# Will this change to a Trainium2 kernel pass its check?

The kernel runs 3 model parts in a row (swinl, fnetl, tinyllama) on the 8 cores of one Trainium2 chip. It is written with Tile and Bass and kept as a source tree under src/, which a build step joins into one file. The check builds it, runs it in the instruction-level simulator with the race detector on, and compares the outputs with a reference. The source before the change passes.

## The change

~~~diff
--- a/src/fnetl/plan.py
+++ b/src/fnetl/plan.py
@@ -25,6 +25,7 @@
     ("t1", "w_dft", 11776, [128, 3, 128], F32),
     ("xTo", "w_dft", 31104, [128, 3, 128], BF16),
     ("xT", "w_dft", 19456, [128, 3, 8, 128], BF16),
-    *((f"y1g{a}", "out", 12288 + 2048 * a, [128, 1024], BF16) for a in range(3)),
+    ("y1g", "out", 12288, [128, 2, 1024], BF16),
+    ("z_rows", "out", 16384, [128, 1024], BF16),
 ]
 
--- a/src/fnetl/tokens.py
+++ b/src/fnetl/tokens.py
@@ -78,6 +78,6 @@
     k.give([done], bank)
     k.exchange.send(name, t["xT"][:, a], t["xTo"][:, a, :], done, repeat="R p f -> S p R f")
 def send_rows(k, a, *after):
-    dst = k.t[f"y1g{a}"][:].rearrange("p (h c) -> p h c", h=8)
+    dst = (k.t["z_rows"][:] if a == 2 else k.t["y1g"][:, a, :]).rearrange("p (h c) -> p h c", h=8)
     k.exchange.send(f"y1g{a}", dst, k.t["y1o"][:, a, :], k.at[f"y1o{a}"], *after, repeat="R (h b) c -> S (R b) h c", sizes={"h": 8})
 
--- a/src/schedule.py
+++ b/src/schedule.py
@@ -44,7 +44,7 @@
         k.stream.add(loads)
     nc.scalar.preload_act_table(ACT.Exp)
     swinl_loads.small(k)
-    k.stream.until("w_q1")
+    k.stream.until("w_k1")
     swinl_loads.tables(k, k.sp_side, 1, 2)
     k.stream.until("w_v1")
     swinl_loads.small_late(k)
@@ -64,8 +64,8 @@
     consts.small(k, fnetl_config.EPS)
     k.rank_pool = nc.gpsimd.partition_id()
 def second_loads(k):
-    k.stream.until("w_o", k.at["s3"])
-    swinl_loads.block(k, k.rank_pool, k.at["s3"])
+    k.stream.until("w_o", k.at["s2"])
+    swinl_loads.block(k, k.rank_pool, k.at["s2"])
     fnetl_loads.channels(k, "cos_d", k.pool_side, k.rank_pool)
 def swinl(k):
     nc = k.nc
@@ -131,7 +131,7 @@
         tokens.add(k, f"yf{a}", a, 2 + a)
     mlp.down(k, "d", 0, 0, (k.act, k.act))
     warm(k, 2, 7, hot(k))
-    k.stream.pieces(4, k.at["xT2"])
+    k.stream.pieces(5, k.at["xT2"])
     tokens.first(k, (0, 1), (2, 3), (lambda: fnetl_mlp.up(k, 2, 3, (4, 5, 0, 1)), tokens.nothing))
     fnetl_mlp.down(k, 2, 2, 4, both)
     fnetl_mlp.send(k, 2)
@@ -153,37 +153,38 @@
     ln_mid.send(k, "e")
     fnetl_mlp.up(k, 0, 2, (2, 3))
     mlp.finish(k, "d", 0, ((32, 64), (64, 80)), k.at["y0c0"], k.at["y0c1"])
+    fnetl_mlp.down(k, 0, 0, 4, (k.act, k.act))
     inputs.scale(k, 6)
+    fnetl_mlp.send(k, 0)
     mlp.send_rows(k, k.at["y0d1"])
-    fnetl_mlp.down(k, 0, 0, 4, (k.act, k.act))
 def tinyllama(k):
     inputs.transposed(k)
-    fnetl_mlp.send(k, 0)
     gate_up.matmuls(k, range(8))
     fnetl_mlp.down(k, 1, 0, 6, (k.act, k.act))
     fnetl_mlp.send(k, 1)
     k.pool.wait(k.at["y0c1"])
     down.pad(k)
     mlp.up(k, "e", (2, 3, 6))
-    gate_up.matmuls(k, range(8, 16), (0,))
+    gate_up.matmuls(k, range(8, 12))
     for i in range(2):
         mlp.down(k, "e", i, (2, 6)[i], (k.act, k.act))
         mlp.send(k, "e", i)
+    tokens.send_rows(k, 2)
+    gate_up.matmuls(k, range(12, 16), (0,))
     gate_up.silu(k, 0)
-    tokens.send_rows(k, 2)
+    gate_up.matmuls(k, range(12, 16), (1,))
+    gate_up.silu(k, 1)
     for a in range(2):
         tokens.begin_second(k, a, 2 + a)
         tokens.add(k, f"red2_{a}", a, 2 + a)
-    tokens.second(k, (0, 1), (2, 3), (lambda: gate_up.matmuls(k, range(8, 12), (1,)), lambda: gate_up.matmuls(k, range(12, 16), (1,))))
+    gate_up.transpose(k, 0, 4)
+    tokens.second(k, (0, 1), (2, 3), (lambda: down.first_half(k), tokens.nothing))
     for a in range(2):
         tokens.send_rows(k, a)
-    gate_up.silu(k, 1)
-    gate_up.transpose(k, 0)
-    mlp.finish(k, "e", 6, ((0, 32),))
+    gate_up.transpose(k, 1, 5)
+    down.second_half(k)
+    mlp.finish(k, "e", 2, ((0, 32),))
     mlp.send_last_rows(k, k.at["y0e1"])
-    down.first_half(k)
-    gate_up.transpose(k, 1)
-    down.second_half(k)
     k.rank, k.rank_act = k.nc.sync.partition_id(), k.nc.scalar.partition_id()
     down.finish(k)
 
--- a/src/stores.py
+++ b/src/stores.py
@@ -1,19 +1,21 @@
 ARRIVALS = {
     "y0g": ("y0ng", "y0ng_own"),
     "y0ge": ("y0e",),
-    **{f"y1g{a}": (f"y1g{a}",) for a in range(3)},
+    "z_rows": ("y1g2",),
+    "y1g": ("y1g0", "y1g1"),
     **{f"y2g{n}": (f"y2_{n}",) for n in range(4)},
 }
 def arrivals(k):
     return {name: [k.at[m] for m in marks] for name, marks in ARRIVALS.items()}
 def run(k, outs):
     t, (y0, y1, y2) = k.t, outs
-    rows = y0.rearrange("(g r b) c -> g b r c", r=8, b=16)
-    parts = [(rows[g], t["y0g"][16 * g : 16 * g + 16]) for g in range(2, 8)]
-    parts += [(y1[128 * a : 128 * a + 128, :], t[f"y1g{a}"][:]) for a in (2, 0, 1)]
-    parts += [(rows[g], t["y0ge"][16 * g : 16 * g + 16]) for g in range(2)]
-    for out, src in parts:
-        k.nc.sync.dma_start(out=out, in_=src, cond=k.rank == 0)
+    for out, rows in (
+        (y0[256:, :].rearrange("(g p) c -> p g c", p=128), t["y0g"][:]),
+        (y1[256:, :], t["z_rows"][:]),
+        (y1[:256, :].rearrange("(a p) c -> p a c", p=128), t["y1g"][:]),
+        (y0[:256, :].rearrange("(g p) c -> p g c", p=128), t["y0ge"][:]),
+    ):
+        k.nc.sync.dma_start(out=out, in_=rows, cond=k.rank == 0)
     for n in range(4):
         queue, rank = ((k.nc.sync, k.rank), (k.nc.scalar, k.rank_act))[n % 2]
         queue.dma_start(out=y2[:, 512 * n : 512 * n + 512], in_=t[f"y2g{n}"][32:, :], cond=rank == 0)
--- a/src/swinl/attention.py
+++ b/src/swinl/attention.py
@@ -97,6 +97,7 @@
     qkv.v_out(k, 0, 6, dve)
     qkv.keys_out(k, 1, 7)
     scores(k, 2)
+    loads()
     row_max(k, 2)
     exp(k, 1)
     transpose(k, 0, 0)
@@ -106,7 +107,6 @@
     qkv.q_out(k, 2, 7, act)
     exp(k, 2)
     scores(k, 3)
-    loads()
     row_max(k, 3)
     qkv.keys(k, 2, 6)
     qkv.keys_out(k, 2, 6)
--- a/src/swinl/mlp.py
+++ b/src/swinl/mlp.py
@@ -91,7 +91,8 @@
         k.at[f"y0c{n}"] = copy(k, k.act, t["y0"][64:128, 384 * n : 384 * n + 384], out[64:128, :])
         k.give([k.at[f"y0c{n}"]], b0 + n)
 def send_rows(k, *after):
-    to_rank0(k, "y0ng", lambda r: [(k.t["y0g"][32:128, r, :], k.t["y0"][32:128, :])], *after)
+    rows = lambda r: [(k.t["y0g"][16 * r : 16 * r + 16, g - 2, :], k.t["y0"][16 * g : 16 * g + 16, :]) for g in range(2, 8)]
+    to_rank0(k, "y0ng", rows, *after)
 def send_last_rows(k, *after):
-    k.exchange.send("y0e", k.t["y0ge"][:], k.t["y0"][:32, :], *after, repeat="R p c -> S p R c")
+    k.exchange.send("y0e", k.t["y0ge"][:], k.t["y0"][:32, :], *after, repeat="R (g b) c -> S (R b) g c", sizes={"g": 2})
 
--- a/src/swinl/plan.py
+++ b/src/swinl/plan.py
@@ -51,7 +51,7 @@
     ("hide", "x2", 21856, [128, 3, 2, 128], BF16),
     ("parte", "w_dft", 27648, [128, 2, 768], BF16),
     ("x1c", "w_o", 0, [128, 768], BF16),
-    ("y0g", "out", 0, [128, 8, 768], BF16),
-    ("y0ge", "w_mlp2", 0, [32, 8, 768], BF16),
+    ("y0g", "out", 0, [128, 6, 768], BF16),
+    ("y0ge", "out", 9216, [128, 2, 768], BF16),
 ]
 
--- a/src/tinyllama/down.py
+++ b/src/tinyllama/down.py
@@ -41,7 +41,7 @@
         done = copy(k, lane, t["y2"][rows, :], y[rows, :])
         k.exchange.send(f"y2g_{n}", t[f"y2g{n}"][32:, :], t["y2"][32 * n : 32 * n + 12, :], done, repeat="R b f -> S (R b) f")
     for n in range(4):
-        got, z = t[f"y2g{n}"][:], t["y1g2"][:, 512 * (n % 2) : 512 * (n % 2) + 512]
+        got, z = t[f"y2g{n}"][:], t["z_rows"][:, 512 * (n % 2) : 512 * (n % 2) + 512]
         k.dve.wait(k.at[f"y2g_{n}"], k.at["y2g_zero"], k.at["y1g2"])
         k.at[f"y2_{n}"] = k.dve.mark(nc.vector.tensor_tensor(out=got, in0=got, in1=z, op=OP.add))
 
--- a/src/tinyllama/gate_up.py
+++ b/src/tinyllama/gate_up.py
@@ -26,10 +26,9 @@
     k.dve.then(nc.vector.scalar_tensor_tensor(out=gated, in0=th, scalar=1.0, in1=g, op0=OP.add, op1=OP.mult))
     k.at[f"hid3_{c}"] = k.dve.mark(nc.vector.scalar_tensor_tensor(out=t["hid3"][:, lo:hi], in0=u, scalar=t["rms"][:, 1:2], in1=gated, op0=OP.mult, op1=OP.mult))
     k.give([k.at[f"hid3_{c}"]], *BANKS[c])
-def transpose(k, c):
+def transpose(k, c, b):
     nc, t = k.nc, k.t
     lo, hi = CHUNKS[c]
-    b = 2 + c
     k.take(b)
     k.pe.wait(k.at[f"hid3_{c}"])
     pt = k.arena.bank(b, dtype=BF16)[:, :384].rearrange("p (k c) -> p k c", c=128)
~~~

## Review

The change moves output tiles, PE bank use, DMA order and stream marks. Which files make up src/, and what are they named?

~~~text
$ wc -l src/*
    1 src/NAME
  206 src/build.py
   37 src/common/arena.py
   62 src/common/consts.py
   12 src/common/exchange.py
   26 src/common/gather.py
   38 src/common/kernel.py
   22 src/common/lanes.py
   19 src/common/norm.py
   47 src/common/stream.py
    3 src/common/types.py
    4 src/common/warm.py
    4 src/fnetl/config.py
   65 src/fnetl/fourier.py
   16 src/fnetl/loads.py
   39 src/fnetl/mlp.py
   29 src/fnetl/plan.py
   30 src/fnetl/tables.py
   82 src/fnetl/tokens.py
    6 src/main.py
  188 src/schedule.py
   23 src/shards.py
   19 src/stores.py
  147 src/swinl/attention.py
    9 src/swinl/config.py
   50 src/swinl/ln_in.py
   59 src/swinl/ln_mid.py
   38 src/swinl/loads.py
   26 src/swinl/mix.py
   96 src/swinl/mlp.py
   25 src/swinl/oproj.py
   56 src/swinl/plan.py
   49 src/swinl/qkv.py
    3 src/tinyllama/config.py
   46 src/tinyllama/down.py
   47 src/tinyllama/gate_up.py
   41 src/tinyllama/inputs.py
   14 src/tinyllama/loads.py
   21 src/tinyllama/plan.py
 1705 total
~~~

The listing shows 1705 lines in total, with the order of work in src/schedule.py (188 lines). In which order do the phases issue their instructions?

~~~text
$ cat -n src/schedule.py | sed -n '1,80p'
1	from src import stores
2	from src.common import consts
3	from src.common.kernel import Kernel
4	from src.common.types import ACT
5	from src.common.warm import warm
6	from src.fnetl import config as fnetl_config
7	from src.fnetl import fourier
8	from src.fnetl import loads as fnetl_loads
9	from src.fnetl import mlp as fnetl_mlp
10	from src.fnetl import plan as fnetl_plan
11	from src.fnetl import tables, tokens
12	from src.swinl import attention, ln_in, ln_mid
13	from src.swinl import loads as swinl_loads
14	from src.swinl import mix, mlp, oproj
15	from src.swinl import plan as swinl_plan
16	from src.tinyllama import down, gate_up, inputs
17	from src.tinyllama import loads as tiny_loads
18	from src.tinyllama import plan as tiny_plan
19	def run(tc, ins, outs):
20	    k = Kernel(tc, ins)
21	    for plan in (consts.PLAN, swinl_plan.PLAN, fnetl_plan.PLAN, tiny_plan.PLAN):
22	        k.put(plan)
23	    done = {}
24	    with tc.tile_critical(name="stack", done=done):
25	        start(k)
26	        swinl(k)
27	        fnetl(k)
28	        tinyllama(k)
29	        k.close(done, stores.arrivals(k))
30	    stores.run(k, outs)
31	def hot(k, name="w_up1"):
32	    return k.t[name][:].rearrange("p k c -> p (k c)")[:, :512]
33	def start(k):
34	    nc, t = k.nc, k.t
35	    for loads in (
36	        swinl_loads.stream(k),
37	        swinl_loads.stream_out(k),
38	        fnetl_loads.stream_tables(k),
39	        swinl_loads.stream_mlp(k),
40	        fnetl_loads.stream(k),
41	        tiny_loads.stream_gate_up(k),
42	        tiny_loads.stream_down(k),
43	    ):
44	        k.stream.add(loads)
45	    nc.scalar.preload_act_table(ACT.Exp)
46	    swinl_loads.small(k)
47	    k.stream.until("w_q1")
48	    swinl_loads.tables(k, k.sp_side, 1, 2)
49	    k.stream.until("w_v1")
50	    swinl_loads.small_late(k)
51	    fnetl_loads.small(k)
52	    tiny_loads.small(k)
53	    consts.first(k)
54	    k.pe.wait(k.at["ident"])
55	    warm(k, 46, 7, t["ident"], 128)
56	    ln_in.normalize(k)
57	    ln_in.columns(k)
58	    warm(k, 8, 7, t["ident"], 128)
59	    consts.reversal(k)
60	    k.at["v_ones"] = k.pool.mark(nc.gpsimd.memset(t["v"][:, :, :, 32:33], 1.0))
61	    nc.gpsimd.remote_dma_hostgen_rebase()
62	    ln_in.transposed(k)
63	    consts.windows(k)
64	    consts.small(k, fnetl_config.EPS)
65	    k.rank_pool = nc.gpsimd.partition_id()
66	def second_loads(k):
67	    k.stream.until("w_o", k.at["s3"])
68	    swinl_loads.block(k, k.rank_pool, k.at["s3"])
69	    fnetl_loads.channels(k, "cos_d", k.pool_side, k.rank_pool)
70	def swinl(k):
71	    nc = k.nc
72	    attention.run(k, lambda: second_loads(k))
73	    k.exchange.send("x_got", k.t["x_got"][:], k.t["x_own"][:], k.at["x_own"], rearrange="R (S b) f -> S (R b) f")
74	    nc.scalar.preload_act_table(ACT.Gelu_apprx_tanh)
75	    fnetl_loads.channels(k, "sin_d", k.pool_side, k.rank_pool)
76	    k.stream.pieces(6, k.at["mix_got2"])
77	    consts.one_hot(k, 7)
78	    tables.spread(k, 2)
79	    consts.mean8(k, 3)
80	    inputs.gain(k, 7)
~~~

The order of phases after line 80 is not yet known. What do lines 81 to 160 of src/schedule.py issue around the moved stream pieces and sends?

~~~text
$ cat -n src/schedule.py | sed -n '81,160p'
81	    oproj.begin(k)
82	    warm(k, 10, 6, hot(k, "w_v"))
83	    mix.transpose(k, 0, 4)
84	    ln_in.more_columns(k)
85	    mix.transpose(k, 1, 5)
86	    oproj.add(k, 0)
87	    mix.transpose(k, 2, 3)
88	    oproj.add(k, 1)
89	    oproj.residual(k)
90	    oproj.add(k, 2)
91	    warm(k, 4, 7, hot(k, "w_v"))
92	    ln_mid.normalize(k)
93	    ln_mid.transposed(k)
94	    ln_mid.send(k, "c")
95	    ln_mid.to_channels(k)
96	    warm(k, 6, 7, hot(k, "w_v"))
97	    tables.transpose(k, (2, 3, 6))
98	    ln_mid.send(k, "d", k.at["h2cg"])
99	    k.stream.pieces(3, k.at["h2cg"], k.at["x1_1"], *(k.at[f"mix_got{m}_sent"] for m in range(3)))
100	    k.pe.wait(k.at["w_up1"])
101	    warm(k, 8, 7, hot(k))
102	    mlp.up(k, "c", (4, 5, 6))
103	    mlp.down_channels(k, (0, 1, 7))
104	    fourier.begin(k)
105	    mlp.up(k, "d", (4, 5, 6))
106	    warm(k, 6, 0, hot(k))
107	def fnetl(k):
108	    t, both = k.t, (k.dve, k.act)
109	    for i in range(3):
110	        fourier.add(k, i)
111	    warm(k, 2, 0, hot(k))
112	    fourier.send_rows(k)
113	    k.stream.pieces(2, k.at["redc2"])
114	    fourier.positions(k, 2, 1, 7, k.dve)
115	    warm(k, 2, 0, hot(k))
116	    fourier.channels(k, 2, 0, both)
117	    fourier.send(k, 2)
118	    fourier.positions(k, 0, 2, 2, k.dve)
119	    for a in range(2):
120	        fourier.channels(k, a, (4, 0)[a], both)
121	        fourier.send(k, a)
122	    warm(k, 5, 7, hot(k))
123	    tokens.begin_first(k, 2, 6)
124	    tokens.add(k, "yf2", 2, 6)
125	    tokens.first(k, (2,), (6,), (lambda: tokens.begin_first(k, 0, 2), lambda: tokens.begin_first(k, 1, 3)))
126	    k.stream.pieces(3, k.at["yf2"])
127	    tokens.send_transposed(k, "xT2", t["x1hi"][:, 2, :], 2, k.at["x1hi2"], 7, k.dve)
128	    tokens.low_part(k, 2)
129	    for a in range(2):
130	        warm(k, 2, 7, hot(k))
131	        tokens.add(k, f"yf{a}", a, 2 + a)
132	    mlp.down(k, "d", 0, 0, (k.act, k.act))
133	    warm(k, 2, 7, hot(k))
134	    k.stream.pieces(4, k.at["xT2"])
135	    tokens.first(k, (0, 1), (2, 3), (lambda: fnetl_mlp.up(k, 2, 3, (4, 5, 0, 1)), tokens.nothing))
136	    fnetl_mlp.down(k, 2, 2, 4, both)
137	    fnetl_mlp.send(k, 2)
138	    for a in range(2):
139	        tokens.send_transposed(k, f"xT{a}", t["x1hi"][:, a, :], a, k.at[f"x1hi{a}"], (7, 6)[a], k.dve)
140	    for a in range(2):
141	        tokens.low_part(k, a)
142	    k.stream.pieces(3, k.at["red2_2"])
143	    tokens.begin_second(k, 2, 6)
144	    for i in (1, 2):
145	        mlp.down(k, "d", i, (0, 4)[i % 2], (k.act, k.act))
146	    warm(k, 8, 7, hot(k))
147	    tokens.add(k, "red2_2", 2, 6)
148	    for i in range(3):
149	        mlp.send(k, "d", i, k.at["red2_2"])
150	    tokens.second(k, (2,), (6,), (tokens.nothing, lambda: mlp.critical_rows(k, 2)))
151	    tokens.send_transposed(k, "z", t["y1o"][:, 2, :], 2, k.at["y1o2"], 7, k.dve)
152	    k.stream.until("w_dn3_3", k.at["z"])
153	    ln_mid.send(k, "e")
154	    fnetl_mlp.up(k, 0, 2, (2, 3))
155	    mlp.finish(k, "d", 0, ((32, 64), (64, 80)), k.at["y0c0"], k.at["y0c1"])
156	    inputs.scale(k, 6)
157	    mlp.send_rows(k, k.at["y0d1"])
158	    fnetl_mlp.down(k, 0, 0, 4, (k.act, k.act))
159	def tinyllama(k):
160	    inputs.transposed(k)
~~~

src/schedule.py line 134 shows 4 pieces behind xT2, which the change makes 5. Which banks does src/tinyllama/gate_up.py take and give, as the change splits its matmuls and moves the silu and transposes?

~~~text
$ cat -n src/tinyllama/gate_up.py | sed -n '1,47p'
1	from src.common.types import ACT, BF16, OP
2	from src.tinyllama.config import CHUNKS
3	from src.tinyllama.inputs import ORDER
4	BANKS = ((0, 1), (4, 5))
5	def matmuls(k, tiles, chunks=(0, 1)):
6	    nc, t = k.nc, k.t
7	    for c in chunks:
8	        if tiles[0] == 0:
9	            k.take(*BANKS[c])
10	    for i in tiles:
11	        kt = ORDER[i]
12	        k.pe.wait(k.at[f"hT3_{kt}"], k.at[f"w_gate{kt // 4}"], k.at[f"w_up3{kt // 4}"])
13	        for c in chunks:
14	            lo, hi = CHUNKS[c]
15	            for b, w in zip(BANKS[c], ("w_gate", "w_up3")):
16	                inst = nc.tensor.matmul(k.arena.bank(b)[:, : hi - lo], lhsT=t["hT3"][:, kt, :], rhs=t[w][:, kt, lo:hi], start=i == 0, stop=i == 15)
17	            if i == 15:
18	                k.at[f"gu{c}"] = k.pe.mark(inst)
19	def silu(k, c):
20	    nc, t = k.nc, k.t
21	    lo, hi = CHUNKS[c]
22	    g, u = (k.arena.bank(b)[:, : hi - lo] for b in BANKS[c])
23	    th, gated = t["th"][:, lo:hi], t["gated"][:, lo:hi]
24	    k.act.wait(k.at[f"gu{c}"], k.at["rms"])
25	    k.dve.wait(k.act.mark(nc.scalar.activation(th, g, ACT.Tanh, scale=t["rms"][:, 0:1])), k.at["rms"])
26	    k.dve.then(nc.vector.scalar_tensor_tensor(out=gated, in0=th, scalar=1.0, in1=g, op0=OP.add, op1=OP.mult))
27	    k.at[f"hid3_{c}"] = k.dve.mark(nc.vector.scalar_tensor_tensor(out=t["hid3"][:, lo:hi], in0=u, scalar=t["rms"][:, 1:2], in1=gated, op0=OP.mult, op1=OP.mult))
28	    k.give([k.at[f"hid3_{c}"]], *BANKS[c])
29	def transpose(k, c):
30	    nc, t = k.nc, k.t
31	    lo, hi = CHUNKS[c]
32	    b = 2 + c
33	    k.take(b)
34	    k.pe.wait(k.at[f"hid3_{c}"])
35	    pt = k.arena.bank(b, dtype=BF16)[:, :384].rearrange("p (k c) -> p k c", c=128)
36	    for j in range(3):
37	        at = lo + 128 * j
38	        w = min(128, hi - at)
39	        inst = nc.tensor.transpose(pt[:w, j, :], t["hid3"][:, at : at + w], t["ident"][:])
40	    k.act.wait(k.pe.mark(inst))
41	    if c == 0:
42	        done = k.act.mark(nc.scalar.copy(t["hidT3"][:, :3, :], pt))
43	    else:
44	        nc.scalar.copy(t["hidT3"][:, 3:5, :], pt[:, :2, :])
45	        done = k.act.mark(nc.scalar.copy(t["hidT3"][:64, 5, :], pt[:64, 2, :]))
46	    k.at[f"hidT3_{c}"] = done
47	    k.give([done], b)
~~~

gate_up.matmuls uses banks 0, 1 for chunk 0 and 4, 5 for chunk 1, given back in silu; matmuls with tile 0 takes them. The stream pieces counts change in src/schedule.py line 134. How do until and pieces in src/common/stream.py count loads and attach waits?

~~~text
$ cat -n src/common/stream.py | sed -n '1,47p'
1	RING = 3
2	HEAD = 11
3	PIECE = 4096
4	class Stream:
5	    def __init__(self, k):
6	        self.k, self.n, self.queue, self.begun = k, 0, [], []
7	        self.ring = [k.tc.alloc_semaphore(f"load_{i}") for i in range(RING + HEAD)]
8	    def add(self, loads):
9	        for name, dst, src in loads:
10	            rows = dst.shape[1] if len(dst.shape) == 3 else 1
11	            step = rows
12	            while step > 1 and 2 * step * dst.shape[-1] > PIECE:
13	                step = -(-step // 2)
14	            for lo in range(0, rows, step):
15	                hi = min(lo + step, rows)
16	                part = (dst, src) if rows == 1 else (dst[:, lo:hi, :], src[:, lo:hi, :])
17	                self.queue.append((name if hi == rows else None, *part))
18	    def until(self, last, *after):
19	        self.k.sp.wait(*after)
20	        while self.issue() != last:
21	            pass
22	    def pieces(self, n, *after):
23	        self.k.sp.wait(*after)
24	        for _ in range(n):
25	            self.issue()
26	    def issue(self):
27	        k = self.k
28	        name, dst, src = self.queue.pop(0)
29	        i, turn = (RING + self.n, 0) if self.n < HEAD else ((self.n - HEAD) % RING, (self.n - HEAD) // RING)
30	        self.n += 1
31	        if turn:
32	            k.sp.wait((self.ring[i], 16 * turn))
33	        k.nc.sync.dma_start(out=dst, in_=src).then_inc(self.ring[i], 16)
34	        self.begun.append((self.ring[i], 16 * (turn + 1)))
35	        if name:
36	            k.at[name], self.begun = self.begun, []
37	        return name
38	class Side:
39	    def __init__(self, k, lane, name):
40	        self.k, self.lane, self.name, self.n = k, lane, name, 0
41	    def load(self, parts, *after):
42	        sem = self.k.tc.alloc_semaphore(f"{self.name}_{self.n}")
43	        self.n += 1
44	        self.lane.wait(*after)
45	        for dst, src in parts:
46	            self.lane.e.dma_start(out=dst, in_=src).then_inc(sem, 16)
47	        return sem, 16 * len(parts)
~~~

until pops the queue to a name; the ring has 3 semaphores after 11 single ones, and each reuse waits for the preceding turn. The places of the tiles in zones decide the sharing of bytes. Which tiles does src/swinl/plan.py put in zones out, w_mlp2, w_dft, w_in and w_o, and at what offsets?

~~~text
$ cat -n src/swinl/plan.py | sed -n '1,56p'
1	from src.common.types import BF16, F32
2	PLAN = [
3	    ("w_q", "w_in", 0, [128, 6, 384], BF16),
4	    ("w_k", "w_in", 4608, [128, 6, 384], BF16),
5	    ("w_v", "w_in", 9216, [128, 6, 384], BF16),
6	    ("vtab", "w_in", 13824, [128, 3, 480], BF16),
7	    ("w_o", "w_o", 0, [128, 6, 768], BF16),
8	    ("w_up1", "w_mlp1", 0, [128, 6, 384], BF16),
9	    ("w_dn1", "w_mlp1", 4608, [128, 3, 768], BF16),
10	    ("colb", "const", 1152, [128, 48], BF16),
11	    ("rows", "const", 1248, [6, 128], BF16),
12	    ("cols", "const", 1504, [128, 60], F32),
13	    ("b_o", "const", 1760, [1, 768], BF16),
14	    ("b_dn1", "const", 3296, [1, 768], BF16),
15	    ("st1", "const", 4832, [128, 2, 12], F32),
16	    ("mv1", "const", 4928, [128, 2, 4], F32),
17	    ("mx", "const", 4960, [128, 6, 4], F32),
18	    ("rs", "const", 5056, [128, 3, 8], F32),
19	    ("st2", "const", 5152, [128, 12], F32),
20	    ("mv2", "const", 5216, [128, 4], F32),
21	    ("xw", "w_in", 16704, [128, 2, 768], BF16),
22	    ("p", "w_in", 19776, [128, 2, 4, 256], BF16),
23	    ("xn", "w_l3", 0, [128, 2, 768], BF16),
24	    ("hT", "w_l3", 3072, [128, 6, 256], BF16),
25	    ("qT", "w_l3", 6144, [128, 3, 256], BF16),
26	    ("kT", "w_l3", 7680, [128, 3, 256], BF16),
27	    ("v", "w_l3", 9216, [128, 2, 12, 33], BF16),
28	    ("pT", "w_l3", 25088, [128, 4, 8, 128], BF16),
29	    ("mix", "w_l3", 14912, [128, 3, 2, 128], BF16),
30	    ("mix_got", "w_l3", 17984, [128, 3, 2, 128], BF16),
31	    ("mixT", "w_l3", 19520, [128, 2, 3, 4, 32], BF16),
32	    ("x_own", "w_l3", 33280, [128, 768], BF16),
33	    ("x_got", "w_l3", 21056, [128, 768], BF16),
34	    ("b_v", "w_l3", 24128, [1, 384], BF16),
35	    ("x1", "x2", 0, [128, 768], F32),
36	    ("xn2", "x2", 3072, [128, 768], BF16),
37	    ("y0", "x2", 4608, [128, 768], BF16),
38	    ("h2c", "x2", 6144, [128, 6, 48], BF16),
39	    ("h2d", "x2", 6720, [128, 6, 48], BF16),
40	    ("h2e", "x2", 7296, [128, 6, 32], BF16),
41	    ("h2cg", "w_l3", 45056, [128, 8, 6, 48], BF16),
42	    ("hidc", "w_l3", 49664, [128, 3, 3, 128], BF16),
43	    ("partc", "w_l3", 51968, [128, 6, 384], BF16),
44	    ("redc", "w_l3", 56576, [128, 6, 384], BF16),
45	    ("h2dg", "w_in", 0, [128, 8, 6, 48], BF16),
46	    ("hidd", "w_in", 4608, [128, 3, 3, 128], BF16),
47	    ("partd", "w_in", 6912, [128, 3, 768], BF16),
48	    ("redd", "w_in", 11520, [128, 3, 768], BF16),
49	    ("rede", "w_in", 16128, [128, 2, 768], BF16),
50	    ("h2eg", "w_in", 0, [128, 8, 6, 32], BF16),
51	    ("hide", "x2", 21856, [128, 3, 2, 128], BF16),
52	    ("parte", "w_dft", 27648, [128, 2, 768], BF16),
53	    ("x1c", "w_o", 0, [128, 768], BF16),
54	    ("y0g", "out", 0, [128, 8, 768], BF16),
55	    ("y0ge", "w_mlp2", 0, [32, 8, 768], BF16),
56	]
~~~

The other plans are not yet shown, while lines 54 and 55 of src/swinl/plan.py put y0g in out and y0ge in w_mlp2. Which tiles does src/fnetl/plan.py hold, and at what offsets?

~~~text
$ grep -rnE '"' src/fnetl/plan.py
3:    ("cs", "w_dft", 0, [128, 2, 1024], BF16),
4:    ("tT", "w_dft", 4096, [128, 3, 2, 384], BF16),
5:    ("t_rows", "w_dft", 8704, [128, 2, 3, 384], BF16),
6:    ("rows2", "x2", 14848, [8, 5, 128], BF16),
7:    ("w_up2", "w_mlp2", 0, [128, 8, 512], BF16),
8:    ("w_dn2", "w_mlp2", 8192, [128, 4, 1024], BF16),
9:    ("gains", "x2", 13824, [128, 4, 128], BF16),
10:    ("b_up2b", "const", 5280, [128, 4], BF16),
11:    ("b_up2", "const", 5312, [128, 4], F32),
12:    ("x1o", "w_dft", 30528, [128, 3, 96], BF16),
13:    ("xs", "w_dft", 29184, [128, 3, 128], BF16),
14:    ("pq", "w_dft", 27648, [128, 2, 384], BF16),
15:    ("xrow", "x2", 7680, [16, 3, 8, 128], BF16),
16:    ("part2", "w_o", 0, [128, 3, 1024], BF16),
17:    ("red2", "w_dft", 13312, [128, 3, 1024], BF16),
18:    ("x1hi", "w_o", 6144, [128, 3, 128], BF16),
19:    ("x1lo", "w_o", 6912, [128, 3, 128], BF16),
20:    ("y1o", "w_o", 7680, [128, 3, 128], BF16),
21:    ("st3", "w_dft", 32128, [128, 3, 6], F32),
22:    ("mv3", "w_dft", 32224, [128, 3, 8], F32),
23:    ("x1f", "w_in", 19200, [128, 3, 128], F32),
24:    ("hid2", "w_dft", 8704, [128, 4, 3, 128], BF16),
25:    ("t1", "w_dft", 11776, [128, 3, 128], F32),
26:    ("xTo", "w_dft", 31104, [128, 3, 128], BF16),
27:    ("xT", "w_dft", 19456, [128, 3, 8, 128], BF16),
28:    *((f"y1g{a}", "out", 12288 + 2048 * a, [128, 1024], BF16) for a in range(3)),
~~~

Which tiles does src/tinyllama/plan.py hold, and at what offsets, above all y2g and hid3, for overlap with zones out and w_dft?

~~~text
$ grep -rnE '"' src/tinyllama/plan.py
3:    ("w_gate", "w_l3", 0, [128, 16, 704], BF16),
4:    ("w_up3", "w_l3", 22528, [128, 16, 704], BF16),
5:    ("w_dn3", "w_l3", 45056, [128, 6, 2048], BF16),
6:    ("g_rows", "const", 7168, [16, 128], BF16),
7:    ("g_col", "const", 7424, [128, 16], F32),
8:    ("ms", "const", 7488, [128, 8], F32),
9:    ("rms_own", "w_dft", 32320, [128, 2], F32),
10:    ("rms", "w_dft", 32352, [128, 2], F32),
11:    ("square", "w_dft", 32384, [128, 128], BF16),
12:    ("hT3", "w_dft", 0, [128, 16, 128], BF16),
13:    ("th", "w_dft", 4096, [128, 704], F32),
14:    ("hid3", "w_dft", 6912, [128, 704], BF16),
15:    ("hidT3", "w_in", 4608, [128, 6, 128], BF16),
16:    ("part3", "w_in", 6912, [128, 2048], BF16),
17:    ("y2", "w_in", 21248, [128, 512], BF16),
18:    ("gated", "w_dft", 8704, [128, 704], F32),
19:    ("red3", "x2", 17760, [96, 2048], BF16),
20:    *((f"y2g{n}", "x2", 7680 + 1024 * n, [128, 512], BF16) for n in range(4)),
~~~

y0g, y0ge, y1g and z_rows lie apart in out. partd covers w_in 6912 to 11520 and part3 6912 to 11008, hidd and hidT3 share 4608. The change gives to_rank0 six pieces of 16 rows, each from partitions 16 g on to partitions 16 r on. How does src/common/gather.py define the transfers?

~~~text
$ cat -n src/common/gather.py | sed -n '1,26p'
1	from concourse.libnrt import ArmIdentity
2	from concourse.replica_groups import CoreAddress, get_dma_mask_from_physical, logical_to_physical_core_id
3	def route(arm):
4	    phys = logical_to_physical_core_id(arm.logical - arm.logical % 8, arm.node_id_4)
5	    to = CoreAddress.from_physical(phys)
6	    return to.pnc, to.rid, get_dma_mask_from_physical(arm.pa.phys, phys)
7	def to_rank0(k, name, pieces, *after):
8	    got, sent = k.tc.alloc_semaphore(f"{name}_got", fresh=True), k.tc.alloc_semaphore(f"{name}_sent")
9	    n, g = len(pieces(0)), k.nc.gpsimd
10	    chip = [ArmIdentity(i, n=512) for i in range(8)]
11	    total = n * sum(route(arm)[2].bit_count() for arm in chip if arm.logical % 8)
12	    k.pool.wait(*after)
13	    for arm in g.switch_core_id():
14	        rank = arm.logical % 8
15	        engines = 0
16	        if rank:
17	            pid, rid, mask = route(arm)
18	            engines = mask.bit_count()
19	            for dst, src in pieces(rank):
20	                g.remote_dma(dst, src, remote_sem=got, local_sem=sent, pid=pid, routing_id=rid, dma_engine_mask=mask)
21	            g.sem_inc(got, total)
22	        if engines < 16:
23	            g.sem_inc(sent, n * (16 - engines))
24	    k.at[name] = got, total
25	    k.sent.append((sent, 16 * n))
26	    k.at[name + "_own"] = k.pool_side.load(pieces(0))
~~~

to_rank0 scales got and sent by n, 1 before and 6 in the change. What does src/fnetl/loads.py queue in the stream?

~~~text
$ grep -rnE '(for |def |return|t\[|load|rank|range|step|add)' src/fnetl/loads.py
3:from src.swinl.loads import runs, tiled
4:def stream_tables(k):
5:    return [(name, k.t["t_rows"][:, j], tiled(k.ins["fnetl_" + name])) for j, name in enumerate(("cos_t", "sin_t"))]
6:def stream(k):
7:    return [("w_up2", k.t["w_up2"][:], tiled(k.ins["fnetl_w_m0up"])), ("w_dn2", k.t["w_dn2"][:], runs(k.ins["fnetl_w_m0down"]))]
8:def channels(k, name, side, rank):
10:    rows = lambda j: k.ins["fnetl_" + name][bass.ds(rank * 16 + 128 * j, 16), :]
11:    k.at[name] = side.load([(k.t["cs"][16 * j : 16 * j + 16, i, :], rows(j)) for j in range(8)])
12:def small(k):
13:    names = ["fnetl_" + n for n in (*NORM_ROWS, "b_m0down")]
14:    parts = [(k.t["rows2"][:, i, :], k.ins[n].rearrange("(h c) -> h c", c=128)) for i, n in enumerate(names)]
15:    parts.append((k.t["b_up2b"][:], k.ins["fnetl_b_m0up"].rearrange("(p k) -> p k", p=128)))
16:    k.at["rows2"] = k.sp_side.load(parts)
~~~

Which pieces does src/tinyllama/loads.py queue, since one more piece now follows the wait for xT2 instead of that for red2_2 and those after it move one place forward?

~~~text
$ cat -n src/tinyllama/loads.py | sed -n '1,14p'
1	from src.swinl.loads import tiled
2	def stream_down(k):
3	    t, src, out = k.t, k.ins["tinyllama_w_down"], []
4	    for i, (lo, hi) in enumerate(((0, 2), (2, 4), (4, 5))):
5	        out.append((f"w_dn3_{i}", t["w_dn3"][:, lo:hi, :], tiled(src[128 * lo : 128 * hi, :])))
6	    return out + [("w_dn3_3", t["w_dn3"][:64, 5, :], src[640:, :])]
7	def stream_gate_up(k):
8	    t, ins, out = k.t, k.ins, []
9	    for i in range(4):
10	        for name, src in (("w_gate", "tinyllama_w_gate"), ("w_up3", "tinyllama_w_up")):
11	            out.append((f"{name}{i}", t[name][:, 4 * i : 4 * i + 4, :], tiled(ins[src][512 * i : 512 * i + 512, :])))
12	    return out
13	def small(k):
14	    k.at["g_rows"] = k.sp_side.load([(k.t["g_rows"][:], k.ins["tinyllama_g_m"].rearrange("(k c) -> k c", c=128))])
~~~

Counted by step, the piece moved from red2_2 to xT2 is w_gate rows 8 and 9 (w_l3 11264 to 14080). Banks of down.first_half inside tokens.second are still open, as is the guard of part3 over partd. What do lines 1 to 46 of src/tinyllama/down.py take, write and wait for?

~~~text
$ cat -n src/tinyllama/down.py | sed -n '1,46p'
1	from src.common.lanes import copy
2	from src.common.types import OP
3	from src.tinyllama.config import HID_TILES
4	BANKS = (6, 7, 0, 1)
5	SUM = 4
6	def part(k, n, tiles):
7	    nc, t = k.nc, k.t
8	    for m in tiles:
9	        w = 64 if m == HID_TILES - 1 else 128
10	        inst = nc.tensor.matmul(k.arena.bank(BANKS[n]), lhsT=t["hidT3"][:w, m, :], rhs=t["w_dn3"][:w, m, 512 * n : 512 * n + 512], start=m == 0, stop=m == HID_TILES - 1)
11	    return inst
12	def first_half(k):
13	    k.take(*BANKS)
14	    k.pe.wait(k.at["hidT3_0"], k.at["w_dn3_0"], k.at["w_dn3_1"])
15	    for n in range(4):
16	        part(k, n, range(3))
17	def second_half(k):
18	    t = k.t
19	    k.pe.wait(k.at["hidT3_1"], *(k.at[f"w_dn3_{i}"] for i in range(4)))
20	    for n in range(4):
21	        m = k.pe.mark(part(k, n, range(3, HID_TILES)))
22	        lane, c = (k.dve, k.act)[n % 2], slice(512 * n, 512 * n + 512)
23	        lane.wait(m, *(k.at[f"redd{i}_sent"] for i in range(3)))
24	        bank = k.arena.bank(BANKS[n])
25	        done = copy(k, lane, t["part3"][:, c], bank)
26	        k.give([done], BANKS[n])
27	        k.exchange.send(f"red3_{n}", t["red3"][:, c], t["part3"][32:, c], done, rearrange="R (S b) f -> S (R b) f")
28	def pad(k):
29	    for n in range(4):
30	        k.at["y2g_zero"] = k.pool.mark(k.nc.gpsimd.memset(k.t[f"y2g{n}"][:32, :], 0.0))
31	def finish(k):
32	    nc, t = k.nc, k.t
33	    k.take(SUM)
34	    y = k.arena.bank(SUM)
35	    for n in range(4):
36	        k.pe.wait(k.at[f"red3_{n}"])
37	        rows = slice(32 * n, 32 * n + 32)
38	        m = k.pe.mark(nc.tensor.matmul(y[rows, :], lhsT=t["wsel12"][:], rhs=t["red3"][:, 512 * n : 512 * n + 512], start=True, stop=True, skip_group_check=True))
39	        lane = (k.dve, k.act)[n % 2]
40	        lane.wait(m)
41	        done = copy(k, lane, t["y2"][rows, :], y[rows, :])
42	        k.exchange.send(f"y2g_{n}", t[f"y2g{n}"][32:, :], t["y2"][32 * n : 32 * n + 12, :], done, repeat="R b f -> S (R b) f")
43	    for n in range(4):
44	        got, z = t[f"y2g{n}"][:], t["y1g2"][:, 512 * (n % 2) : 512 * (n % 2) + 512]
45	        k.dve.wait(k.at[f"y2g_{n}"], k.at["y2g_zero"], k.at["y1g2"])
46	        k.at[f"y2_{n}"] = k.dve.mark(nc.vector.tensor_tensor(out=got, in0=got, in1=z, op=OP.add))
~~~

down.first_half takes banks 6, 7, 0, 1, apart from 2 and 3 of tokens.second and from 4 and 5; down.finish takes bank 4. The lines shown close the out offsets, the banks, and the hidT3 and part3 guards. What does the run of the changed kernel report?

## Verdict

1. Memory: y0g ends at 6*768*2 = 9216, y0ge at 9216 + 2*768*2 = 12288, y1g at 16384, z_rows at 18432; no other tile in the swinl, fnetl and tinyllama plans lies in out.
2. Stream: by the sizes in stream.py the piece moved to xT2 is w_gate rows 8, 9 (w_l3 11264 to 14080), and the one moved to red2_2 is w_up3 rows 10, 11 (36608 to 39424). v ends at 10800, mix starts at 14912, x_own ends at 34816, h2cg starts at 45056: no tenant. w_dn3, over h2cg and redc, still waits for z.
3. s2 for s3: x_own starts at 33280, where pT ends; w_o and cs show no earlier tenant.
4. Banks: down.first_half holds 6, 7, 0, 1; tokens.second 2, 3; transposes 4, 5 after silu(1) gives them.
5. Overlays: second_half waits redd sent before part3 covers partd; hidT3 over hidd follows PE marks.
6. to_rank0 scales got and sent by n = 6; row mappings (R b) g match the new stores. Likely passes.

Forecast: passes.

## The check

~~~text
tile_stack_swinl_fnetl_tinyllama.py: 37 modules, 1541 lines
Relative error of output 0 in the simulator: 4.289e-03
Relative error of output 1 in the simulator: 5.455e-03
Relative error of output 2 in the simulator: 6.889e-03
1 passed
~~~

## What the pass rests on

The changed kernel passed, as forecast. The bank number given to gate_up.transpose is picked, because the change sets that call between tokens.add, which fills banks 2 and 3, and tokens.second, which reads them. Does bank 2, the old 2 + c for chunk 0, make the check fail, and under which name?

Bank 4 for gate_up.transpose(k, 0, 4) keeps the transposed columns off bank 2, where begin_second and add have just summed red2_0. take(2) knows just the marks of the last give, so it sees no live sum in bank 2. The transposes write 384 BF16 columns, that is the first 192 F32 columns, over the 128 sums and the two columns after them. Of the PE marks, bn_stats on DVE waits for one that is marked before the transposes, so nothing orders its read with that write: a data race.

~~~diff
--- a/src/schedule.py
+++ b/src/schedule.py
@@ -177,7 +177,7 @@
     for a in range(2):
         tokens.begin_second(k, a, 2 + a)
         tokens.add(k, f"red2_{a}", a, 2 + a)
-    gate_up.transpose(k, 0, 4)
+    gate_up.transpose(k, 0, 2)
     tokens.second(k, (0, 1), (2, 3), (lambda: down.first_half(k), tokens.nothing))
     for a in range(2):
         tokens.send_rows(k, a)
~~~

Data race: the race detector likely names a RaceCondition on arena_psum between the PE transpose into bank 2 and the DVE bn_stats read of red2_0 in src/fnetl/tokens.py, normalize.

~~~text
tile_stack_swinl_fnetl_tinyllama.py: 37 modules, 1541 lines
E   concourse.bass_interp.WorkerRaceCondition: Worker process crashed during simulation: 1 (exit code 1), 2 (exit code 1), 4 (exit code 1), 5 (exit code 1), 7 (exit code 1), 8 (exit code 1)
E   Worker 1 raised bass_rust.PsumBankConflict: PSUM bank conflict (core 0): DVE READ(arena_psum) and the earlier PE WRITE(arena_psum) both use PSUM bank 2, partitions 0-31, and nothing orders them: the earlier instruction is PE instruction #829 and engine DVE is only synchronized with PE instructions through #814. Two engines may not access one 2048-byte PSUM bank within the same 32-partition quadrant at the same time, reads included and whether or not their bytes overlap (here partitions 0-127 on PE and 0-127 on DVE): the bank is one single-ported RAM per partition and the hardware does not arbitrate. On trn2 the NEFF runs to completion and NRT reports TRAINIUM_NC_ERROR_TYPE_PSUM_COLLISION (NRT_EXEC_COMPLETED_WITH_ERR, code 1004), a colliding read can return corrupted data and a colliding Activation or DVE write is mostly dropped; measured for every pairing of a PE write, an Activation read or write and a DVE read or write in one block, clean across quadrants and across banks. Order the two with a semaphore wait, or put them on different banks. (neuron-cc's scheduler fences such pa
E   Prior Instruction I-5882 :  PE Matmult out=[dt.bfloat16@arena_psum_set+2304:[[8192, 128], [1, 128]]] in=[dt.bfloat16@timed_kernel/ident_94_set:[[128, 128], [1, 128]], dt.bfloat16@timed_kernel/hid3_198_set+256:[[704, 128], [1, 128]]] start_tensor_calc=True stop_tensor_calc=True is_transpose=True tile_size=(128, 128) tile_position=(0, 0)  update:S[pe_lane]++1 layer=timed_kernel
E   Current Instruction I-5886 : DVE BNStats wait:S[pe_lane]>=120 out=[dt.float32@timed_kernel/st3_178_set:[[18, 128], [1, 6]]] in=[dt.float32@arena_psum_set+1024:[[4096, 128], [1, 128]]]  update:S[dve_lane]++1 layer=timed_kernel
E   Prior WRITE AP: PhysicalAccessPattern(ap=[[8192, 128], [1, 128]], offset=2304, dtype=dt.bfloat16, dynamic_ap_info=None, memref='arena_psum', memsetref='arena_psum_set', shape_register=None, bass_ap=None)
E   Current READ AP: PhysicalAccessPattern(ap=[[4096, 128], [1, 128]], offset=1024, dtype=dt.float32, dynamic_ap_info=None, memref='arena_psum', memsetref='arena_psum_set', shape_register=None, bass_ap=None)
E   Prior Instruction Traceback:
E     File "test_sim_stack_swinl_fnetl_tinyllama.py", line 1161, in test_tile_stack_swinl_fnetl_tinyllama
E       _rtest()
E     File "test_sim_stack_swinl_fnetl_tinyllama.py", line 867, in test_tile_stack_swinl_fnetl_tinyllama
E       _ret = tile_stack_swinl_fnetl_tinyllama_kernel(tc, ins, outs)
E     File "src/main.py:6, in tile_stack_swinl_fnetl_tinyllama_kernel
E       schedule__run(tc, ins, outs)
E     File "src/schedule.py:28, in schedule__run
E       schedule__tinyllama(k)
E     File "src/schedule.py:180, in schedule__tinyllama
E       tinyllama_gate_up__transpose(k, 0, 2)
E     File "src/tinyllama/gate_up.py:38, in tinyllama_gate_up__transpose
E       inst = nc.tensor.transpose(pt[:w, j, :], t["hid3"][:, at : at + w], t["ident"][:])
E   Current Instruction Traceback:
E     File "test_sim_stack_swinl_fnetl_tinyllama.py", line 1161, in test_tile_stack_swinl_fnetl_tinyllama
E       _rtest()
E     File "test_sim_stack_swinl_fnetl_tinyllama.py", line 867, in test_tile_stack_swinl_fnetl_tinyllama
E       _ret = tile_stack_swinl_fnetl_tinyllama_kernel(tc, ins, outs)
E     File "src/main.py:6, in tile_stack_swinl_fnetl_tinyllama_kernel
E       schedule__run(tc, ins, outs)
E     File "src/schedule.py:28, in schedule__run
E       schedule__tinyllama(k)
E     File "src/schedule.py:181, in schedule__tinyllama
E       fnetl_tokens__second(k, (0, 1), (2, 3), (lambda: tinyllama_down__first_half(k), fnetl_tokens__nothing))
E     File "src/fnetl/tokens.py:63, in fnetl_tokens__second
E       done = fnetl_tokens__normalize(k, [(f"red2_{a}", a, bank, 2, k.t["y1o"][:, a, :]) for a, bank in zip(blocks, banks)], meanwhile)
E     File "src/fnetl/tokens.py:37, in fnetl_tokens__normalize
E       k.dve.then(nc.vector.bn_stats(out=t["st3"][:, a, :], in_=v[a][:, :128]))
E   (The other workers' errors are in this exception's `raised`, and on stderr.)
1 failed
~~~

## Why

In src/schedule.py the changed kernel issues gate_up.transpose for chunk 0 between tokens.add, which sums red2_0 in bank 2, and tokens.second, which reads that sum. With the transpose in bank 4, given back by silu(1), the check passed. With bank 2 in its place the check failed: a PE transpose and the DVE bn_stats both used that bank, and nothing ordered them. The runs do not isolate the change's other parts.

The try slipped at the kind of report: it argued from overlapping columns to a data race, likely RaceCondition. The printed name is PsumBankConflict, and the reported write (BF16 offset 2304, F32 1152) starts where the 128-column read from F32 1024 ends.

Chunk 0's transpose held in bank 2 after tokens.second and in bank 4 before it, and failed in bank 2 between tokens.add and tokens.second.

Read before the verdict: src/schedule.py:1-80, src/schedule.py:81-160, src/tinyllama/gate_up.py:1-47, src/common/stream.py:1-47, src/swinl/plan.py:1-56, src/common/gather.py:1-26, src/tinyllama/loads.py:1-14, src/tinyllama/down.py:1-46.
